# Will this change to a Trainium2 kernel pass its check?

The kernel runs 3 model parts in a row (starcoder3, gmlpb, pe) on the 8 cores of one Trainium2 chip. It is written with Tile and Bass and kept as a source tree under src/, which a build step joins into one file. The check builds it, runs it in the instruction-level simulator with the race detector on, and compares the outputs with a reference. The source before the change passes.

## The change

~~~diff
--- a/src/common/exchange.py
+++ b/src/common/exchange.py
@@ -1,10 +1,10 @@
 from contextlib import contextmanager
-from concourse import mybir
+from concourse import bass, mybir
 from concourse.libnrt import PhysicalAddress, get_dma_mask_from_physical, logical_to_physical_core_id
 from src.common.kern import CORES, EVERYONE
 class Meeting:
     def __init__(self, k, cc):
-        self.k, self.cc, self.turn = k, cc, 0
+        self.k, self.cc, self.turn, self.local, self.sources = k, cc, 0, cc.sems[-1], []
     def to_root(self, out, pieces):
         sem = self.cc.sems[self.turn]
         self.turn += 1
@@ -13,29 +13,35 @@
             places = [logical_to_physical_core_id(arm.logical - rank + r, arm.node_id_4) for r in range(CORES)]
             root = PhysicalAddress.from_phys(places[0], node_id=arm.node_id_4)
             masks = [get_dma_mask_from_physical(place, places[0]) for place in places]
-            target = dict(remote_sem=sem, pid=root.pnc, routing_id=root.rid, dma_engine_mask=masks[rank])
+            moves = []
             for piece, rows in pieces:
-                self.cc.remote_dma(piece(rank), rows, **target)
+                moves.append(([bass.Src(rows)], [bass.Dst(piece(rank), rid=root.rid, pnc=root.pnc, write_sem=sem.sem)]))
+            self.cc.remote_dma_fused([bass.RemoteDMATransfer(dma_engine_mask=masks[rank], pieces=moves)])
             if rank == 0:
-                arrivals = sum(bin(mask).count("1") for mask in masks) * len(pieces)
-                self.cc.wait_inc(sem, arrivals, acquire=[out])
-    def exchange(self, out, mine, whole=None, **pattern):
+                self.cc.wait_inc(sem, sum(bin(mask).count("1") for mask in masks), acquire=[out])
+    def exchange(self, out, mine, source=None, **pattern):
         sem = self.cc.sems[self.turn]
         self.turn += 1
-        n = self.cc.remote_dma_broadcast_einops(out, mine, remote_sem=sem, **pattern)
-        self.cc.wait_inc(sem, n, acquire=[out if whole is None else whole])
+        n = self.cc.remote_dma_broadcast_einops(out, mine, remote_sem=sem, local_sem=self.local, **pattern)
+        self.sources.append(mine if source is None else source)
+        self.cc.wait_inc(sem, n, acquire=[out])
+    def over(self):
+        if self.sources:
+            n = len(self.sources) * self.k.nc.gpsimd.remote_dma_broadcast_local_sem_inc
+            self.cc.wait_inc(self.local, n, acquire_for_writing=self.sources)
     def gather(self, out, mine, pattern):
         self.exchange(out, mine, repeat=pattern)
-    def scatter(self, out, mine, pattern):
-        self.exchange(out, mine, rearrange=pattern)
+    def scatter(self, out, mine, pattern, source=None):
+        self.exchange(out, mine, source, rearrange=pattern)
     def gather_turned(self, all_, own):
         self.gather(all_.rearrange("q c b t -> q c (b t)"), own[:].rearrange("q b t -> q (b t)"), "R q f -> S q R f")
     def scatter_rows(self, received, parts):
         self.scatter(received, parts, "R (S p) f -> S (R p) f")
 @contextmanager
 def meeting(k, outs, stream=None, n=None):
-    with k.tc.collective(replica_groups=EVERYONE, shared_outs=outs, sems=n or len(outs), stream=stream) as cc:
+    with k.tc.collective(replica_groups=EVERYONE, shared_outs=outs, sems=(n or len(outs)) + 1, stream=stream) as cc:
         one = Meeting(k, cc)
         yield one
         assert one.turn == (n or len(outs)), "a semaphore of the meeting is not used"
+        one.over()
 
--- a/src/common/flip.py
+++ b/src/common/flip.py
@@ -13,13 +13,16 @@
     if on_act:
         return k.ACT.mark(k.act.activation(out, in_, ACT.Identity, bias=bias, scale=gain))
     return k.DVE.mark(k.dve.tensor_scalar(out, in_, gain, bias, OP.mult, OP.add))
-def turn_rows(k, own, block, blocks, ready, gain, bias, banks, on_act=False):
+def turn_rows(k, own, block, blocks, ready, gain, bias, banks, on_act=False, tiles=None):
     rows, bank = own.shape[-1], banks.take(k.PE)
     k.PE.wait(ready)
     view, turned = flip(k, bank, [block(b) for b in blocks], k.mem["ident"][:], rows)
     (k.ACT if on_act else k.DVE).wait(turned)
     for i, b in enumerate(blocks):
-        point = affine_copy(k, on_act, own[:, i, :], view[:, i, :], gain(b), bias(b))
+        out, in_ = own[:, i, :], view[:, i, :]
+        if tiles:
+            out, in_ = out.rearrange("q (t p) -> q t p", t=tiles), in_.rearrange("q (p t) -> q t p", t=tiles)
+        point = affine_copy(k, on_act, out, in_, gain(b), bias(b))
     banks.free(point)
     return point
 
--- a/src/common/rows.py
+++ b/src/common/rows.py
@@ -1,7 +1,9 @@
 from concourse import bass
 P, OWN = 128, 16
 def own_rows(k, dram, cols):
-    return dram.rearrange("(t q) f -> t q f", q=P)[:, bass.ds(k.pid * OWN, OWN), cols]
+    return dram.rearrange("(t q) f -> q t f", q=P)[bass.ds(k.pid * OWN, OWN), :, cols]
+def own_tile(k, dram, t):
+    return dram[bass.ds(k.pid * OWN + P * t, OWN), :]
 def natural(by_core, first, n):
     cols = by_core[:, :, OWN * first : OWN * (first + n)]
     return cols.rearrange("q c (t p) -> q t c p", p=OWN)
--- a/src/starcoder3/kv.py
+++ b/src/starcoder3/kv.py
@@ -29,5 +29,5 @@
     m = k.mem
     own = m["sc_v_dup"][:].rearrange("r s d -> r (s d)").rearrange_multi_partition("(t p) f -> t p f", t=TILES)
     meet.scatter(m["sc_k_raw"][:], m["sc_k_dup"][:].rearrange("q s t -> q (s t)"), "R q (S t) -> S q R t")
-    meet.scatter(m["sc_v"][:], own, "R t p (S f) -> S (R p) t f")
+    meet.scatter(m["sc_v"][:], own, "R t p (S f) -> S (R p) t f", source=m["sc_v_dup"][:])
 
--- a/src/starcoder3/ln1.py
+++ b/src/starcoder3/ln1.py
@@ -20,7 +20,7 @@
                 x = piece(m[f"sc_x_{i // 2}"][:], i % 2)
                 scaled.append(center_scale(k, piece(n[:], i), x, m["small"][:, 48:50]))
             own, ready = m[f"sc_h_own{g}"], scaled[(tiles.stop - 1) // PIECE]
-            point = turn_rows(k, own, lambda b: block(n[:], b), tiles, ready, gain, bias, banks, on_act=g in (1, 3))
+            point = turn_rows(k, own, lambda b: block(n[:], b), tiles, ready, gain, bias, banks, g in (1, 3), TILES)
             k.over(point, f"sc_h_own{g}")
             first += blocks
         banks.over(k)
--- a/src/starcoder3/loads.py
+++ b/src/starcoder3/loads.py
@@ -1,5 +1,5 @@
-from src.common.rows import own_rows
-from src.starcoder3.config import A, B, P, PIECE, PIECES, TILES, WIDTH
+from src.common.rows import own_rows, own_tile
+from src.starcoder3.config import A, B, P, PIECE, PIECES, WIDTH
 def piece(dram, g):
     return dram[P * PIECE * g : P * PIECE * (g + 1), :].rearrange("(p j) f -> p j f", p=P)
 def whole(k, name, source):
@@ -33,10 +33,9 @@
 def w_down(k, b):
     return whole(k, f"sc_wdown{b}", k.ins["starcoder3_w_down"][P * b : P * b + P, :])
 def residual(k):
-    out, half = [], WIDTH // 2
+    out, x = [], k.ins["starcoder3_x"]
     for c in (A, B):
-        name, rows_ = f"sc_x1{c.name}", slice(16 * c.first, 16 * c.first + c.rows)
-        pairs = [(k.mem[name][:, half * i : half * i + half], k.mem[f"sc_x_{i}"][rows_, :]) for i in range(2)]
-        out.append((name, pairs, "sc_x_0", "sc_x_1"))
+        x1 = k.mem[f"sc_x1{c.name}"]
+        out.append((f"sc_x1{c.name}", [(x1[16 * n : 16 * n + 16, :], own_tile(k, x, t)) for n, t in enumerate(c.tiles)]))
     return out
 
~~~

## Review

The diff adds a shared local semaphore with deferred source release, a fused send to the root, and a residual load that no longer reads sc_x_0 and sc_x_1. Starting from the diff names residual, sc_x1, own_rows, meeting and turn_rows: which lines of src/ call or place them?

~~~text
$ grep -rnE 'residual\(|residual|sc_x1|sc_x_|own_rows|own_tile|meeting\(|turn_rows|to_root|\.scatter|\.gather|\.exchange\(' src
src/starcoder3/down.py:15:        meet.scatter_rows(k.mem[f"sc_{which}_recv{t}"][:], k.mem[f"sc_{which}_part{t}"][:])
src/starcoder3/down.py:19:    residual = [(shifted(k, c.rows, 16 * c.first, ROWS), m[f"sc_x1{c.name}"][:, cols]) for c in CHUNKS]
src/starcoder3/down.py:20:    psum, summed = add_parts(k, bank, received, ROWS, residual)
src/starcoder3/down.py:25:    x1 = m[f"sc_x1{chunk.name}"]
src/starcoder3/layer.py:13:from src.starcoder3 import attend, down, kv, ln1, loads, q, residual, up
src/starcoder3/layer.py:26:    with meeting(k, [m[f"sc_h{g}"][:] for g in range(LAST + 1)] + [m["sc_k_raw"][:], m["sc_v"][:]]) as meet:
src/starcoder3/layer.py:37:    k.stream.send(loads.residual(k))
src/starcoder3/layer.py:41:        residual.add_bias(k, c, "b_o")
src/starcoder3/layer.py:47:    with meeting(k, outs) as meet:
src/starcoder3/layer.py:51:            residual.collect_piece(k, A, j, woven.banks)
src/starcoder3/layer.py:60:        residual.norm(k, A)
src/starcoder3/layer.py:66:        residual.turn_and_send(k, A, meet, BANKS["turn_a"], last_pieces)
src/starcoder3/layer.py:72:        residual.add_bias(k, A, "b_down")
src/starcoder3/layer.py:77:        residual.turn_and_send(k, B, meet, BANKS["turn_b"])
src/starcoder3/layer.py:79:        residual.add_bias(k, B, "b_down")
src/starcoder3/layer.py:90:            residual.collect_piece(k, B, j, sums)
src/starcoder3/layer.py:92:    residual.norm(k, B)
src/starcoder3/layer.py:102:    with meeting(k, [m[f"sc_low_recv{t}"][:] for t in range(TILES)]) as meet:
src/starcoder3/kv.py:31:    meet.scatter(m["sc_k_raw"][:], m["sc_k_dup"][:].rearrange("q s t -> q (s t)"), "R q (S t) -> S q R t")
src/starcoder3/kv.py:32:    meet.scatter(m["sc_v"][:], own, "R t p (S f) -> S (R p) t f")
src/starcoder3/plan.py:10:        at(f"sc_x1{c.name}", [c.rows, WIDTH], BF16, s + 6144 * i, ("start", "end"))
src/starcoder3/plan.py:49:    at("sc_x_0", [ROWS, WIDTH // 2], BF16, RC, ("start", "sc_ln1"))
src/starcoder3/plan.py:50:    at("sc_x_1", [ROWS, WIDTH // 2], BF16, RB + 4 * SLOT, ("start", "sc_ln1"))
src/starcoder3/rest.py:51:            return k.mem[f"sc_x1{chunk.name}"][first : first + 16, :]
src/starcoder3/loads.py:1:from src.common.rows import own_rows
src/starcoder3/loads.py:9:    return [(f"sc_x_{i}", [(k.mem[f"sc_x_{i}"][:], own_rows(k, x, slice(half * i, half * i + half)))]) for i in range(2)]
src/starcoder3/loads.py:35:def residual(k):
src/starcoder3/loads.py:38:        name, rows_ = f"sc_x1{c.name}", slice(16 * c.first, 16 * c.first + c.rows)
src/starcoder3/loads.py:39:        pairs = [(k.mem[name][:, half * i : half * i + half], k.mem[f"sc_x_{i}"][rows_, :]) for i in range(2)]
src/starcoder3/loads.py:40:        out.append((name, pairs, "sc_x_0", "sc_x_1"))
src/starcoder3/attend.py:49:        meet.scatter_rows(k.mem[f"sc_recv{t}"][:], k.mem[f"sc_part{t}"][:])
src/starcoder3/ln1.py:2:from src.common.flip import flip, turn_rows
src/starcoder3/ln1.py:12:        row_stats(k, [lambda i=i: m[f"sc_x_{i // 3}"][:, 512 * (i % 3) : 512 * (i % 3) + 512] for i in range(6)], stats, mv)
src/starcoder3/ln1.py:20:                x = piece(m[f"sc_x_{i // 2}"][:], i % 2)
src/starcoder3/ln1.py:23:            point = turn_rows(k, own, lambda b: block(n[:], b), tiles, ready, gain, bias, banks, on_act=g in (1, 3))
src/starcoder3/ln1.py:39:        meet.gather_turned(k.mem[f"sc_h{g}"][:], k.mem[f"sc_h_own{g}"])
src/starcoder3/residual.py:2:from src.common.flip import turn_rows
src/starcoder3/residual.py:8:    x1, row = k.mem[f"sc_x1{chunk.name}"], k.ins["starcoder3_" + name][:].unsqueeze(0)
src/starcoder3/residual.py:12:    x1, stats = m[f"sc_x1{chunk.name}"], m["small"][0:rows, 16 + 6 * j : 22 + 6 * j]
src/starcoder3/residual.py:25:    x1, n, mv = k.mem[f"sc_x1{chunk.name}"], k.mem[f"sc_n2{chunk.name}"], k.mem["small"][:, 52:54]
(68 lines in all)
~~~

It showed layer.py lines 26, 47 and 102 opening meetings, plan.py 49-50 placing sc_x_0 and sc_x_1 until sc_ln1, and 28 more lines cut off. From the meeting lines: what happens in layer.py between opening and closing the meetings of lines 26 and 47?

~~~text
$ cat -n src/starcoder3/layer.py | sed -n '12,91p'
12	from src.pe import loads as pe_loads
13	from src.starcoder3 import attend, down, kv, ln1, loads, q, residual, up
14	from src.starcoder3.config import A, B, COLS, LAST, TILES, UP_BLOCKS
15	def first_loads(k):
16	    k.stream.send(loads.rows(k))
17	    k.side_stream.send([loads.affine(k), loads.vectors(k), loads.rotation(k), loads.bias_kv(k)])
18	    k.stream.send([load for g in range(4) for load in loads.w_kv(k, g)])
19	    k.stream.send([loads.w_q(k, g) for g in range(4)], max_dma_last_dim=768)
20	def other_vectors(k):
21	    name, dmas = k.vec.loads(1, gm_loads.vectors(k) + pe_loads.vectors(k))
22	    dmas += k.vec.own_loads(1, gm_loads.own_vectors(k), GM_BLOCKS, GM_OWN)
23	    k.stream.send([(name, dmas)] + gm_loads.biases(k))
24	def queries(k):
25	    m = k.mem
26	    with meeting(k, [m[f"sc_h{g}"][:] for g in range(LAST + 1)] + [m["sc_k_raw"][:], m["sc_v"][:]]) as meet:
27	        table(k, ACT.Exp)
28	        warm(k, 28, "start")
29	        ln1.affine(k)
30	        ln1.run(k)
31	        ln1.send(k, meet)
32	        kv.run(k)
33	        kv.send(k, meet)
34	        ln1.vectors(k)
35	        ln1.tables(k)
36	    k.stream.hold([f"sc_h{LAST}"])
37	    k.stream.send(loads.residual(k))
38	    k.stream.send([loads.w_o(k, h) for h in range(3)] + [loads.w_up(k, g) for g in range(3)])
39	    other_vectors(k)
40	    for c in (A, B):
41	        residual.add_bias(k, c, "b_o")
42	    q.run(k)
43	    k.stream.send([loads.w_up(k, 3)])
44	def attention(k):
45	    m, woven = k.mem, attend.Woven(k)
46	    outs = [m[f"sc_recv{t}"][:] for t in range(TILES)] + [m[f"sc_h2{c.name}{half}"][:] for c in (A, B) for half in range(2)]
47	    with meeting(k, outs) as meet:
48	        woven.run("sc_att0", 11)
49	        attend.send(k, meet, [0, 1])
50	        def sum_piece(mixed, j):
51	            residual.collect_piece(k, A, j, woven.banks)
52	        woven.run("sc_att1", 2)
53	        woven.extra = [lambda mixed, j=j: sum_piece(mixed, j) for j in range(COLS)]
54	        woven.parts.evacuate_by(("act",))
55	        woven.run("sc_att2", 1)
56	        attend.send(k, meet, [2])
57	        k.stream.hold(["sc_recv2"])
58	        k.stream.send([loads.w_down(k, b) for b in range(3)])
59	        woven.run("sc_att3", 2)
60	        residual.norm(k, A)
61	        woven.run("sc_att4", 1)
62	        parts = Parts(k, Ring(BANKS["rest"]), ("act",))
63	        def last_pieces(half):
64	            attend.project(k, parts, TILES - 1, half)
65	            parts.banks.over(k)
66	        residual.turn_and_send(k, A, meet, BANKS["turn_a"], last_pieces)
67	        with section(k, "sc_att5"):
68	            for j in range(2, COLS):
69	                attend.project(k, parts, TILES - 1, j)
70	            parts.banks.over(k)
71	        attend.send(k, meet, range(3, TILES))
72	        residual.add_bias(k, A, "b_down")
73	        gm_layer.vectors(k)
74	        up.blocks(k, A, 0)
75	        sum_b(k)
76	        up.blocks(k, A, 1, range(3))
77	        residual.turn_and_send(k, B, meet, BANKS["turn_b"])
78	        up.blocks(k, A, 1, range(3, UP_BLOCKS))
79	        residual.add_bias(k, B, "b_down")
80	    k.stream.hold(["sc_recv4"])
81	    k.stream.send([loads.w_down(k, b) for b in range(3, UP_BLOCKS)])
82	    gm_layer.weights(k)
83	    for b in range(2):
84	        gm_positions.permute(k, b)
85	def sum_b(k):
86	    table(k, ACT.Gelu_apprx_tanh)
87	    with section(k, "sc_sumB"):
88	        sums = Ring(BANKS["sums_b"])
89	        for j in range(COLS):
90	            residual.collect_piece(k, B, j, sums)
91	        sums.over(k)
~~~

Layer.py 47-79 holds one meeting over many engine steps, so the added closing wait at its end would release sources late; line 37 sends the residual loads after the hold on sc_h{LAST}. From plan.py 49-50 printed before: which address and interval does each sent source, sc_x1 and their neighbours have?

~~~text
$ cat -n src/starcoder3/plan.py | sed -n '1,75p'
1	from src.common.kern import BF16, F32
2	from src.starcoder3.config import A, B, CHUNKS, COLS, GROUPS, HALF, HEADS, KT, P, PIECE, PIECES, ROWS, TILES, TOKENS, UP_BLOCKS, WIDTH
3	SLOT = 6144
4	RA, RB, RC, RD, RE, RF, S = 0, 31232, 61952, 92672, 129536, 147968, 166400
5	def place(k, s):
6	    at = k.mem.place
7	    weights(at)
8	    first_norm(at)
9	    for i, c in enumerate(CHUNKS):
10	        at(f"sc_x1{c.name}", [c.rows, WIDTH], BF16, s + 6144 * i, ("start", "end"))
11	    s += 12288
12	    at("sc_bias_kv", [1, 512], BF16, s, ("start", "sc_kv"))
13	    places = {"bias0": s, "att": s + 4096, "mix": s + 16640, "h2own": s + 20480, "end": s + 24320}
14	    attention(at, places)
15	    for h in range(2):
16	        at(f"sc_h2A_own{h}", [128, HALF, A.rows], BF16, places["bias0"] + 2048 + 768 * h, ("sc_collectA", "sc_upA"))
17	        own = places["end"] + 3200 if h else places["h2own"] + 2560
18	        at(f"sc_h2B_own{h}", [128, HALF, B.rows], BF16, own, ("sc_collectA", "sc_upA"))
19	        at(f"sc_h2A{h}", [128, 8, HALF, A.rows], BF16, RA + 6400 * h, ("sc_collectA", "sc_upA"))
20	        at(f"sc_h2B{h}", [128, 8, HALF, B.rows], BF16, RA + 12800 + 9216 * h, ("sc_collectA", "sc_upB"))
21	    at("sc_hidA", [128, UP_BLOCKS, 256], BF16, places["att"], ("sc_upA", "gm_1"))
22	    at("sc_hidB", [128, UP_BLOCKS, 384], BF16, places["att"] + 3072, ("sc_upA", "pe_in"))
23	    at("sc_n2A", [A.rows, WIDTH], BF16, RB, ("sc_collectA", "sc_collectA"))
24	    at("sc_n2B", [48, WIDTH], BF16, RB + SLOT, ("sc_collectA", "sc_upA"))
25	    for t in range(TILES):
26	        at(f"sc_part{t}", [128, WIDTH], BF16, RB + SLOT * t, ("sc_att", "sc_att" if t < 2 else "sc_collectA"))
27	        at(f"sc_recv{t}", [128, WIDTH], BF16, RC + SLOT * t, ("sc_att", "sc_collectA"))
28	        at(f"sc_low_part{t}", [128, 512], BF16, RB + SLOT * t, ("sc_upB", "gm_0"))
29	        at(f"sc_low_recv{t}", [128, 512], BF16, RC + SLOT * t, ("sc_upA", "gm_0"))
30	        at(f"sc_high_part{t}", [128, 512 * (COLS - 1)], BF16, RB + SLOT * t + 1024, ("gm_0", "pe_in"))
31	        at(f"sc_high_recv{t}", [128, 512 * (COLS - 1)], BF16, RD + 5120 * t, ("gm_0", "end"))
32	    at("sc_affine", [128, 4, KT], F32, places["end"] + 2560, ("start", "sc_upA"))
33	    at("vec_rows1", [128, 128], BF16, places["end"] + 2944, ("start", "sc_upA"))
34	    at("sc_affine_raw", [4 * PIECES, P * PIECE], BF16, RC + 4 * SLOT + 1280, ("start", "sc_ln1"))
35	    at("sc_y0", [ROWS, 512], BF16, places["end"], ("gm_0", "end"))
36	    return places
37	def weights(at):
38	    for g in range(4):
39	        at(f"sc_wk{g}", [128, 6, 256], BF16, RB + SLOT * g, ("start", "sc_kv"))
40	        at(f"sc_wv{g}", [128, 6, 256], BF16, RB + SLOT * g + 3072, ("start", "sc_kv"))
41	        at(f"sc_wq{g}", [128, 6, 384], BF16, RE + 4608 * g, ("start", "sc_q"))
42	        at(f"sc_wup{g}", [128, 6, 768], BF16, RD + 9216 * g, ("sc_att" if g == 3 else "start", "sc_upB"))
43	    for h in range(HEADS):
44	        at(f"sc_wo{h}", [128, WIDTH], BF16, RF + SLOT * h, ("start", "sc_collectA"))
45	    for b in range(UP_BLOCKS):
46	        base, first = (RE, "sc_att") if b < 3 else (RF, "sc_upA")
47	        at(f"sc_wdown{b}", [128, WIDTH], BF16, base + SLOT * (b % 3), (first, "gm_1"))
48	def first_norm(at):
49	    at("sc_x_0", [ROWS, WIDTH // 2], BF16, RC, ("start", "sc_ln1"))
50	    at("sc_x_1", [ROWS, WIDTH // 2], BF16, RB + 4 * SLOT, ("start", "sc_ln1"))
51	    at("sc_n", [ROWS, WIDTH], BF16, RC + SLOT, ("start", "sc_ln1"))
52	    own, slots = RC + 2 * SLOT, (RA, RA + 6400, RA + 12800, RA + 22016, RD + 27648)
53	    for g, n in enumerate(GROUPS):
54	        at(f"sc_h_own{g}", [128, n, ROWS], BF16, own, ("start", "sc_kv"))
55	        at(f"sc_h{g}", [128, 8, n, ROWS], BF16, slots[g], ("start", "sc_q"))
56	        own += 160 * n
57	    at("sc_k_rows", [ROWS, 256], BF16, RC + 2 * SLOT + 3840, ("start", "sc_kv"))
58	    at("sc_k_dup", [128, 8, ROWS], BF16, RC + 2 * SLOT + 4352, ("start", "sc_kv"))
59	    at("sc_v_dup", [ROWS, 8, 128], BF16, RC + 3 * SLOT, ("start", "sc_kv"))
60	    at("sc_rot_raw", [128, 2, TILES, 64], BF16, RC + 3 * SLOT + 2048, ("start", "sc_ln1"))
61	    at("vec_rows0", [128, 128], BF16, RC + 3 * SLOT + 4608, ("start", "sc_q"))
62	    at("sc_k_raw", [128, 8, ROWS], BF16, RC + 4 * SLOT, ("start", "sc_q"))
63	def attention(at, places):
64	    s = places["att"]
65	    at("sc_q", [128, HEADS, TOKENS], BF16, s, ("sc_q", "sc_att"))
66	    at("sc_kT", [128, TOKENS], BF16, s + 3840, ("sc_q", "sc_att"))
67	    at("sc_v", [128, TILES, 128], BF16, s + 5120, ("sc_kv", "sc_att"))
68	    for i in range(3):
69	        at(f"sc_p{i}", [128, 512], BF16, s + 6400 + 1024 * i, ("sc_att", "sc_att"))
70	        at(f"sc_pT{i}", [128, 512], BF16, s + 9472 + 1024 * i, ("sc_att", "sc_att"))
71	        at(f"sc_raw{i}", [128, 384], BF16, s + 6400 + 768 * i, ("sc_q", "sc_q"))
72	    for i in range(4):
73	        at(f"sc_turn{i}", [128, 384], BF16, s + 8704 + 768 * i, ("sc_q", "sc_q"))
74	    at("sc_mix", [128, HEADS, TOKENS], BF16, places["mix"], ("sc_att", "sc_collectA"))
75	    at("sc_cos", [128, TOKENS], BF16, places["h2own"], ("start", "sc_q"))
~~~

Plan.py 23-26 puts sc_n2A at RB on sc_part0 and sc_n2B at RB+SLOT on sc_part1, all used inside the meeting of layer.py 47-79; sc_recv0 lies at RC on sc_x_0. Where in src/common are place, over, send and hold defined?

~~~text
$ grep -rnE 'def (place|over|send|hold|collect_piece|norm|turn_and_send|section|end|start|free|mark|wait|__getitem__|residual|release)\b|^class |acquire|release' src/common
src/common/parts.py:1:class Parts:
src/common/kern.py:9:class Engine:
src/common/kern.py:20:class Kern:
src/common/kern.py:41:    def over(self, points, *names):
src/common/arena.py:20:class Placed:
src/common/arena.py:23:    def __getitem__(self, key):
src/common/arena.py:26:class Arena:
src/common/arena.py:32:    def place(self, name, shape, dtype, offset, life):
src/common/arena.py:41:    def __getitem__(self, name):
src/common/stream.py:1:class Stream:
src/common/stream.py:6:    def hold(self, names):
src/common/stream.py:13:    def send(self, loads, **how):
src/common/order.py:2:class Line:
src/common/order.py:6:    def mark(self, instruction):
src/common/order.py:10:    def wait(self, *points):
src/common/order.py:18:class Ring:
src/common/order.py:26:    def free(self, points, at=None):
src/common/order.py:28:    def over(self, k):
src/common/order.py:33:def section(k, name):
src/common/setup.py:6:def place(k, offset):
src/common/root.py:2:class Output:
src/common/root.py:6:    def send(self, meet):
src/common/root.py:12:class LastOutput:
src/common/root.py:15:    def send(self, meet, i):
src/common/rope.py:2:class Rotation:
src/common/rope.py:5:    def start(self, psum, ready, bias, scale):
src/common/vectors.py:2:class Vectors:
src/common/attention.py:3:class Tile:
src/common/attention.py:7:class Attention:
src/common/attention.py:57:    def over(self):
src/common/exchange.py:5:class Meeting:
src/common/exchange.py:21:                self.cc.wait_inc(sem, arrivals, acquire=[out])
src/common/exchange.py:26:        self.cc.wait_inc(sem, n, acquire=[out if whole is None else whole])
~~~

It gave Arena.place and __getitem__ at arena.py 32 and 41, Kern.over at kern.py 41, Stream.send at stream.py 13. From arena.py 20-41: does an overlapping placement only get checked against static lives, or does it allocate a tile that waits for the release of the earlier owner?

~~~text
$ cat -n src/common/arena.py | sed -n '1,70p'
1	import math
2	from concourse import mybir
3	from src.stages import WHEN
4	SLAB = 207 * 1024
5	BANKS = {
6	    "scores": (0, 1),
7	    "turned": (2, 3),
8	    "mixed": 4,
9	    "beside": (5, 6, 7),
10	    "first_norm": (0, 1, 2, 3, 4),
11	    "queries": (0, 1, 2, 3, 4, 5),
12	    "rotation": (6, 7),
13	    "turn_a": (1, 2, 3),
14	    "hidden": (0, 1, 2, 3, 4, 5),
15	    "sums_b": (6, 7),
16	    "turn_b": (0, 1, 6, 7),
17	    "low": (4, 5, 6),
18	    "rest": (6, 7),
19	}
20	class Placed:
21	    def __init__(self, name, handle, touch):
22	        self.name, self.handle, self.touch, self.shape = name, handle, touch, handle.shape
23	    def __getitem__(self, key):
24	        self.touch(self.name, self.handle)
25	        return self.handle[key]
26	class Arena:
27	    def __init__(self, nc, touch):
28	        self.nc, self.touch = nc, touch
29	        self.base = -(-nc.sbuf_base // 32) * 32
30	        nc.alloc_sbuf_tensor("arena", [128, SLAB], mybir.dt.uint8)
31	        self.placed, self.tensors = [], {}
32	    def place(self, name, shape, dtype, offset, life):
33	        size, life = math.prod(shape[1:]) * mybir.dt.size(dtype), (WHEN[life[0]], WHEN[life[1]])
34	        assert offset % 32 == 0 and offset + size <= SLAB, (name, offset, size)
35	        for other, at, length, lives in self.placed:
36	            apart = at + length <= offset or offset + size <= at or lives[1] < life[0] or life[1] < lives[0]
37	            assert apart, f"{name} {offset, size, life} meets {other} {at, length, lives}"
38	        self.placed.append((name, offset, size, life))
39	        handle = self.nc.alloc_sbuf_tensor_at(name, list(shape), dtype, offset=self.base + offset)
40	        self.tensors[name] = Placed(name, handle, self.touch)
41	    def __getitem__(self, name):
42	        return self.tensors[name]
~~~

Arena.py 34-37 asserts alignment, size and that address ranges or stages are apart, and line 39 allocates at a fixed offset; indexing a placed tensor calls touch at line 24, whose definition is not in this file. From kern.py 41 and the touch passed to Arena: what does touch do, what does over release, and what waits for an earlier owner of the same bytes?

~~~text
$ cat -n src/common/kern.py | sed -n '1,75p'
1	from concourse import mybir
2	from src.common.arena import Arena
3	from src.common.order import Line
4	BF16, F32 = mybir.dt.bfloat16, mybir.dt.float32
5	OP, ACT = mybir.AluOpType, mybir.ActivationFunctionType
6	AX = mybir.AxisListType
7	CORES = 8
8	EVERYONE = [list(range(CORES))]
9	class Engine:
10	    def __init__(self, k, engine, line):
11	        self.k, self.engine, self.line = k, engine, line
12	    def __getattr__(self, name):
13	        method = getattr(self.engine, name)
14	        def call(*args, **kwargs):
15	            for operand in (*args, *kwargs.values()):
16	                if hasattr(operand, "tensor"):
17	                    self.k.users.setdefault(operand.tensor.name, set()).add(self.line)
18	            return method(*args, **kwargs)
19	        return call
20	class Kern:
21	    def __init__(self, tc, ins, outs):
22	        self.tc, self.nc, self.ins, self.outs = tc, tc.nc, ins, outs
23	        nc = tc.nc
24	        self.pid = nc.sync.partition_id()
25	        self.section_id, self.touched, self.listed, self.users = 0, None, None, {}
26	        self.mem = Arena(nc, self.touch)
27	        self.banks = [nc.alloc_psum_tensor(f"bank{i}", [128, 512], F32) for i in range(8)]
28	        engines = (("pe", nc.tensor), ("act", nc.scalar), ("dve", nc.vector), ("pool", nc.gpsimd))
29	        self.lines = [Line(self, engine, name + "_line") for name, engine in engines]
30	        self.PE, self.ACT, self.DVE, self.POOL = self.lines
31	        self.pe, self.act, self.dve, self.pool = (Engine(self, line.engine, line) for line in self.lines)
32	        self.sp = nc.sync
33	    def touch(self, name, tensor):
34	        if self.touched is not None:
35	            self.touched[name] = tensor
36	    def ends(self, tensor):
37	        lines = self.users.get(tensor[:].tensor.name, ())
38	        if not lines or any(not line.count for line in lines):
39	            lines = self.lines
40	        return [(line, line.count) for line in lines if line.count]
41	    def over(self, points, *names):
42	        points = points if isinstance(points, list) else [points]
43	        if all(point[2] == self.section_id for point in points):
44	            for name in names:
45	                self.listed[name] = points
46	    def affine(self, name, tile):
47	        i = ("g_a", "b_a", "g_m", "b_m").index(name)
48	        return self.mem["sc_affine"][:, i, tile : tile + 1]
49	    def bank(self, i):
50	        self.touch(i, self.banks[i])
51	        return self.banks[i][:]
52	    def bank16(self, i):
53	        return self.bank(i).bitcast(BF16)
~~~

Besides Kern, the library must show how a passed local_sem changes a send and what acquire_for_writing does. From the names local_sem and acquire_for_writing of the diff: which files and lines of lib/concourse define them?

~~~text
$ grep -rnE 'local_sem\b|acquire_for_writing|def (remote_dma\w*|wait_inc|collective)\b' lib/concourse
(library or docs, not printed)
~~~

Kern.py 33-45 shows that touch records tensors and over records points under their names; no wait there covers an earlier owner. The library hits named open_sends.py 1-2, where a send with a semaphore of the kernel may still read the descriptor rings. From there: when does Tile order or refuse a later write to such a send's source?

~~~text
$ cat -n lib/concourse/open_sends.py | sed -n '1,70p'
(library or docs, not printed)
~~~

For the sends that the file checks (lines 4-6), the file refuses a program that resets the rings while a send counting on a semaphore of the kernel may still read them, since for a reset Tile awaits its own completion semaphores alone; memory reuse was not answered. Layer.py 60 and 66 name residual.norm and turn_and_send: does residual.py write sc_n2A inside the meeting?

~~~text
$ cat -n src/starcoder3/residual.py | sed -n '1,60p'
1	from src.common.collect import add_parts
2	from src.common.flip import turn_rows
3	from src.common.kern import OP
4	from src.common.norm_rows import center_scale, inverse_root
5	from src.common.order import Ring, section
6	from src.starcoder3.config import HALF, PIECE, WIDTH, block, piece
7	def add_bias(k, chunk, name):
8	    x1, row = k.mem[f"sc_x1{chunk.name}"], k.ins["starcoder3_" + name][:].unsqueeze(0)
9	    k.pool.dma_start(out=x1[:], in_=row.to_broadcast([chunk.rows, WIDTH]), accum_op=OP.add, max_dma_last_dim=3072)
10	def collect_piece(k, chunk, j, banks):
11	    m, rows, cols, bank = k.mem, chunk.rows, slice(512 * j, 512 * j + 512), banks.take(k.PE)
12	    x1, stats = m[f"sc_x1{chunk.name}"], m["small"][0:rows, 16 + 6 * j : 22 + 6 * j]
13	    psum, summed = add_parts(k, bank, [m[f"sc_recv{t}"][:, cols] for t in chunk.tiles], rows, [])
14	    k.DVE.wait(summed)
15	    banks.free(k.DVE.mark(k.dve.tensor_tensor(x1[:, cols], psum, x1[:, cols], OP.add)))
16	    k.DVE.wait_own()
17	    k.DVE.mark(k.dve.bn_stats(stats, x1[:, cols]))
18	def norm(k, chunk):
19	    rows, mv = chunk.rows, k.mem["small"][:, 52:54]
20	    with section(k, f"sc_norm{chunk.name}"):
21	        k.DVE.mark(k.dve.bn_aggr(mv[:rows, :], k.mem["small"][:rows, 16:52].rearrange("p (n s) -> p n s", s=6)))
22	        k.DVE.wait_own()
23	        inverse_root(k, mv[:rows, 1:2])
24	def scale(k, chunk, half):
25	    x1, n, mv = k.mem[f"sc_x1{chunk.name}"], k.mem[f"sc_n2{chunk.name}"], k.mem["small"][:, 52:54]
26	    return [center_scale(k, piece(n[:], g), piece(x1[:], g), mv) for g in (2 * half, 2 * half + 1)]
27	def turn(k, chunk, half, ready, banks):
28	    own, n, points = k.mem[f"sc_h2{chunk.name}_own{half}"], k.mem[f"sc_n2{chunk.name}"], []
29	    gain, bias = (lambda b: k.affine("g_m", b)), (lambda b: k.affine("b_m", b))
30	    for i in range(2):
31	        blocks, out = range(HALF * half + PIECE * i, HALF * half + PIECE * (i + 1)), own[:, PIECE * i : PIECE * (i + 1), :]
32	        points.append(turn_rows(k, out, lambda b: block(n[:], b), blocks, ready[i], gain, bias, banks, on_act=i == 0))
33	    k.over(points, f"sc_h2{chunk.name}_own{half}")
34	def turn_and_send(k, chunk, meet, free, pieces=lambda half: None):
35	    name, banks = chunk.name, Ring(free)
36	    for half in range(2):
37	        with section(k, f"sc_turn{name}{half}"):
38	            scaled = scale(k, chunk, half)
39	            pieces(half)
40	            turn(k, chunk, half, scaled, banks)
41	            banks.over(k)
42	        meet.gather_turned(k.mem[f"sc_h2{name}{half}"][:], k.mem[f"sc_h2{name}_own{half}"])
~~~

Yes: residual.py 38 scales into sc_n2A from line 26 and line 42 sends afterwards, while the closing wait comes only after layer.py 79. The library hits also pointed to tile_rust.pyi 672 and 828: does Tile hold a later write to a source until the send ends when local_sem is given, or only until it is triggered?

~~~text
$ cat -n lib/concourse/tile_rust.pyi | sed -n '800,860p'
(library or docs, not printed)
~~~

Tile_rust.pyi 826-829 says that strict_bb_all_engine_barrier and a Sync add_manual_dep do not cover the completion of a send with local_sem; it was silent on ordinary dependencies. The library hits also gave bass_interp.py 1549: what retires such a send's read for the race detector, its own local_sem wait alone or also an arrival?

~~~text
$ cat -n lib/concourse/bass_interp.py | sed -n '1530,1600p'
(library or docs, not printed)
~~~

Bass_interp.py 1548-1550 covers an access to a receiving core's memory for which that core has no announcing semaphore: it is retired by the local_sem of the sender once the count of the sender's group is full; the local source was not covered there. Starting from local_sem and acquire_for_writing in the diff: what do the docs say must order a source's rewrite, and does the build refuse one that comes earlier?

~~~text
$ grep -rnE 'local_sem|acquire_for_writing' docs
(library or docs, not printed)
~~~

The docs grep showed in 02-tile.md 319 that a Sync add_manual_dep and tc.strict_bb_all_engine_barrier() do not cover the completion of a send with local_sem, and no line there mentions a build refusal of an early rewrite. That point, the meetings that call to_root, and the row order of attention's readers stay unread. What does the check of the changed kernel report?

## Verdict

1. The change gives each broadcast of a meeting one shared local semaphore and announces its count in Meeting.over, after the body of the meeting.
2. Before, exchange passed no local_sem; Tile likely waited for its own completion before a source was rewritten.
3. Weighs most: plan.py 23 and 26 put sc_n2A and sc_part0 both at RB, and plan.py 24 and 26 put sc_n2B and sc_part1 both at RB+SLOT. arena.py 35-37 lets addresses overlap if the stages are apart. layer.py 49 sends sc_part0 and sc_part1; line 66 reaches residual.py 26, which scales into sc_n2A, and line 77 into sc_n2B. The wait comes after layer.py 79. tile_rust.pyi 828 and 02-tile.md 319 say that strict_bb_all_engine_barrier and a Sync add_manual_dep do not cover the completion of such a send. residual.py 13 needs arrivals in sc_recv, which likely do not prove that this core's own sends have ended. It fires: data race.
4. Row order: own_rows now puts the core's 16 positions first and the tile second, ln1 passes TILES to turn_rows, and residual.py 32 keeps the default, so the norm is likely consistent.
5. Residual from DRAM: layer.py 37 sends it, but Stream's handling of the shorter tuple was not read; open, lighter.
6. Fused to_root count per mask, and a ring reset refused by open_sends.py: open, lighter.

Forecast: data race.

## The check

~~~text
tile_stack_starcoder3_gmlpb_pe.py: 50 modules, 1861 lines
E   concourse.bass_interp.WorkerRaceCondition: Worker process crashed during simulation: 1 (exit code 1), 2 (exit code 1), 3 (exit code 1), 4 (exit code 1), 5 (exit code 1), 6 (exit code 1), 7 (exit code 1), 8 (exit code 1)
E   Worker 1 raised bass_rust.RaceCondition: Single-core race (core 0)
E   WRITE(timed_kernel/sc_n2A_185) without proper synchronization with prior op READ(timed_kernel/sc_part0_187) that updates collective_9_88 to 16, but this WRITE only waited on collective_9_88 >= 0. The prior op reads the source of core 0's remote-DMA group 9: 8 of 8 directions arrived; core 0 semaphore 124: arrival value 22, this WRITE is ordered after 32; core 5 semaphore 124: arrival value 22, this WRITE is ordered after 16; core 1 semaphore 124: arrival value 22, this WRITE is ordered after 16; core 6 semaphore 124: arrival value 22, this WRITE is ordered after 16; core 3 semaphore 124: arrival value 22, this WRITE is ordered after 16; core 2 semaphore 124: arrival value 22, this WRITE is ordered after 16; core 7 semaphore 124: arrival value 22, this WRITE is ordered after 16; core 4 semaphore 124: arrival value 22, this WRITE is ordered after 16 (semaphore values counted in increments since the start of the program).
E   Prior Instruction I-1344 :  PL RemoteDMABroadcastHostgenTriggerAnt wait:S[monotonic_255]>=R[Pool_monotonic_255_cnt] out=[dt.bfloat16@timed_kernel/sc_recv0_188_set:[[3072, 128], [1, 3072]]] in=[dt.bfloat16@timed_kernel/sc_part0_187_set:[[3072, 128], [1, 3072]]] contiguous_bytes=6144 remote_sem=124 remote_sem_name=collective_0_88 local_sem_update=SyncUpdate(sync_type='semaphore', id=133, ant_name='collective_9_88', update_mode='sem-add-imm', update_value=16, update_reg=None) src_stride_d=4194304 src_stride_i=262144 src_stride_j=0 dst_stride_s=4194304 dst_stride_i=262144 dst_stride_j=0 dim_i=16 dim_j=1 dst_shared=False cce=0 cce_dtype=0 replica_group_size=8 port_peer_only=False  layer=timed_kernel
E   Current Instruction I-1617 : DVE TensorScalarPtr wait:S[dve_line]>=124 out=[dt.bfloat16@timed_kernel/sc_n2A_185_set:[[3072, 32], [1, 768]]] in=[dt.bfloat16@timed_kernel/sc_x1A_153_set:[[3072, 32], [1, 768]], dt.float32@timed_kernel/small_106_set+52:[[64, 32], [1, 1]], dt.float32@timed_kernel/small_106_set+53:[[64, 32], [1, 1]]] op0=AluOpType.subtract reverse0=False op1=AluOpType.mult reverse1=False apply_transpose=False is_tensor_scalar_addr=False is_scalar_tensor_tensor=False is_tensor_tensor_scan=False negate_second_output=False  update:S[dve_line]++1 layer=timed_kernel
E   Prior READ AP: PhysicalAccessPattern(ap=[[3072, 16], [1, 3072]], offset=0, dtype=dt.bfloat16, dynamic_ap_info=None, memref='timed_kernel/sc_part0_187', memsetref='timed_kernel/sc_part0_187_set', shape_register=None, bass_ap=None)
E   Current WRITE AP: PhysicalAccessPattern(ap=[[3072, 32], [1, 768]], offset=0, dtype=dt.bfloat16, dynamic_ap_info=None, memref='timed_kernel/sc_n2A_185', memsetref='timed_kernel/sc_n2A_185_set', shape_register=None, bass_ap=None)
E   Shadow view of prior READ:765
E   Shadow view of current WRITE:853
E   Prior Instruction Traceback:
E     File "test_sim_stack_starcoder3_gmlpb_pe.py", line 1161, in test_tile_stack_starcoder3_gmlpb_pe
E       _rtest()
E     File "test_sim_stack_starcoder3_gmlpb_pe.py", line 867, in test_tile_stack_starcoder3_gmlpb_pe
E       _ret = tile_stack_starcoder3_gmlpb_pe_kernel(tc, ins, outs)
E     File "src/main.py:7, in tile_stack_starcoder3_gmlpb_pe_kernel
E       schedule__run(common_kern__Kern(tc, ins, outs))
E     File "src/schedule.py:17, in schedule__run
E       schedule__program(k)
E     File "src/schedule.py:25, in schedule__program
E       starcoder3_layer__attention(k)
E     File "src/starcoder3/layer.py:49, in starcoder3_layer__attention
E       starcoder3_attend__send(k, meet, [0, 1])
E     File "src/starcoder3/attend.py:49, in starcoder3_attend__send
E       meet.scatter_rows(k.mem[f"sc_recv{t}"][:], k.mem[f"sc_part{t}"][:])
E     File "src/common/exchange.py:39, in scatter_rows
E       self.scatter(received, parts, "R (S p) f -> S (R p) f")
E     File "src/common/exchange.py:35, in scatter
E       self.exchange(out, mine, source, rearrange=pattern)
E     File "src/common/exchange.py:25, in exchange
E       n = self.cc.remote_dma_broadcast_einops(out, mine, remote_sem=sem, local_sem=self.local, **pattern)
E     File "concourse/tile.py", line 989, in remote_dma_broadcast_einops
E     File "concourse/bass.py", line 830, in remote_dma_broadcast_einops
E   Current Instruction Traceback:
E     File "test_sim_stack_starcoder3_gmlpb_pe.py", line 1161, in test_tile_stack_starcoder3_gmlpb_pe
E       _rtest()
E     File "test_sim_stack_starcoder3_gmlpb_pe.py", line 867, in test_tile_stack_starcoder3_gmlpb_pe
E       _ret = tile_stack_starcoder3_gmlpb_pe_kernel(tc, ins, outs)
E     File "src/main.py:7, in tile_stack_starcoder3_gmlpb_pe_kernel
...
E     File "src/common/kern.py:18, in call
E       return method(*args, **kwargs)
E   caused by RuntimeError: in instruction I-1617: OpDebugInfo(OpDebugInfoData { op_name: None, tensorizer_id: None, filename: Some("tile_stack_starcoder3_gmlpb_pe.py"), lineno: Some(116), bass_funcname: Some("common_kern__Engine.__getattr__.<locals>.call"), kernel_name: Some("test_tile_stack_starcoder3_gmlpb_pe:timed_kernel"), 
E   (The other workers' errors are in this exception's `raised`, and on stderr.)
1 failed
~~~

## Finding the cause

The check answered with a data race: DVE writes sc_n2A in I-1617 while Pool's send I-1344 may read sc_part0, whose local count of 16 on collective_9_88 this write does not await. The traceback points to tile.py 989. From the names wait_inc and local_sem: which lines of lib/concourse/tile.py define the wait and its counting?

~~~text
$ grep -rnE 'def wait_inc|local_sem|acquire_for_writing|def remote_dma|class .*Collective' lib/concourse/tile.py
(library or docs, not printed)
~~~

The grep pointed to the class text at tile.py 603-680 and to wait_inc at 727-801, with the local slot rules at 632-652. From there: may one local slot be waited for twice in one block?

~~~text
$ cat -n lib/concourse/tile.py | sed -n '624,703p'
(library or docs, not printed)
~~~

The class text at tile.py 632-654 says that nothing may be sent on a local slot after a wait that Pool does not execute, so a count of that kind in the middle, with sends on the shared slot still to come, is barred. To see which other sends rely on the shared slot: where does src/ open meetings and send?

~~~text
$ grep -rnE 'meeting\(|\.(gather|scatter|gather_turned|scatter_rows|exchange|to_root)\(|whole=|def vectors|WHEN|remote_dma|collective\(' src
src/stages.py:3:WHEN = {name: i for i, name in enumerate(STAGES)}
src/starcoder3/down.py:15:        meet.scatter_rows(k.mem[f"sc_{which}_recv{t}"][:], k.mem[f"sc_{which}_part{t}"][:])
src/starcoder3/layer.py:26:    with meeting(k, [m[f"sc_h{g}"][:] for g in range(LAST + 1)] + [m["sc_k_raw"][:], m["sc_v"][:]]) as meet:
src/starcoder3/layer.py:47:    with meeting(k, outs) as meet:
src/starcoder3/layer.py:102:    with meeting(k, [m[f"sc_low_recv{t}"][:] for t in range(TILES)]) as meet:
src/starcoder3/kv.py:31:    meet.scatter(m["sc_k_raw"][:], m["sc_k_dup"][:].rearrange("q s t -> q (s t)"), "R q (S t) -> S q R t")
src/starcoder3/kv.py:32:    meet.scatter(m["sc_v"][:], own, "R t p (S f) -> S (R p) t f", source=m["sc_v_dup"][:])
src/starcoder3/loads.py:10:def vectors(k):
src/starcoder3/attend.py:49:        meet.scatter_rows(k.mem[f"sc_recv{t}"][:], k.mem[f"sc_part{t}"][:])
src/starcoder3/ln1.py:34:def vectors(k):
src/starcoder3/ln1.py:39:        meet.gather_turned(k.mem[f"sc_h{g}"][:], k.mem[f"sc_h_own{g}"])
src/starcoder3/residual.py:42:        meet.gather_turned(k.mem[f"sc_h2{name}{half}"][:], k.mem[f"sc_h2{name}_own{half}"])
src/pe/layer.py:17:        meet.scatter_rows(k.mem[f"pe_recv{t}"][:], k.mem[f"pe_part{t}"][:])
src/pe/layer.py:23:    with meeting(k, [m["pe_h"][:], y1.all[:]]) as meet:
src/pe/layer.py:28:        meet.gather_turned(m["pe_h"][:], m["pe_h_own"])
src/pe/layer.py:39:    with meeting(k, recv + [m["pe_h2"][:], high[0].all[:], *k.rest.buffers(range(3, 5))]) as meet:
src/pe/layer.py:53:        meet.gather_turned(m["pe_h2"][:], m["pe_h2_own"])
src/pe/layer.py:56:    with meeting(k, recv + [high[1].all[:]] + [half[:] for half in halves]) as meet:
src/pe/loads.py:2:def vectors(k):
src/common/arena.py:3:from src.stages import WHEN
src/common/arena.py:33:        size, life = math.prod(shape[1:]) * mybir.dt.size(dtype), (WHEN[life[0]], WHEN[life[1]])
src/common/root.py:8:        meet.to_root(self.all[:], pieces)
src/common/root.py:19:        meet.to_root(buffer[:], pieces)
src/common/exchange.py:19:            self.cc.remote_dma_fused([bass.RemoteDMATransfer(dma_engine_mask=masks[rank], pieces=moves)])
src/common/exchange.py:25:        n = self.cc.remote_dma_broadcast_einops(out, mine, remote_sem=sem, local_sem=self.local, **pattern)
src/common/exchange.py:30:            n = len(self.sources) * self.k.nc.gpsimd.remote_dma_broadcast_local_sem_inc
src/common/exchange.py:33:        self.exchange(out, mine, repeat=pattern)
src/common/exchange.py:35:        self.exchange(out, mine, source, rearrange=pattern)
src/common/exchange.py:37:        self.gather(all_.rearrange("q c b t -> q c (b t)"), own[:].rearrange("q b t -> q (b t)"), "R q f -> S q R f")
src/common/exchange.py:39:        self.scatter(received, parts, "R (S p) f -> S (R p) f")
src/common/exchange.py:41:def meeting(k, outs, stream=None, n=None):
src/common/exchange.py:42:    with k.tc.collective(replica_groups=EVERYONE, shared_outs=outs, sems=(n or len(outs)) + 1, stream=stream) as cc:
src/gmlpb/layer.py:10:def vectors(k):
src/gmlpb/layer.py:25:    meet.gather(m[f"gm_h{b}"][:], m["gm_h_own"][:], "R q b t -> S q b R t")
src/gmlpb/layer.py:32:    meet.gather(all_.rearrange("p c t s -> p c (t s)"), stats, "R p f -> S p R f")
src/gmlpb/layer.py:42:        meet.scatter_rows(m[f"gm_recv{b}{t}"][:], m[f"gm_part{t}"][:])
src/gmlpb/layer.py:48:    with meeting(k, outs) as meet:
src/gmlpb/loads.py:3:def vectors(k):
~~~

The grep listed the sends; layer.py 42 of src/gmlpb sends gm_part{t} into gm_recv{b}{t}, so one source name may be sent for two values of b in one meeting. Does the code around it write gm_part{t} again before that meeting ends?

~~~text
$ cat -n src/gmlpb/layer.py | sed -n '8,85p'
8	from src.pe import layer as pe_layer
9	from src.pe.config import SCALE
10	def vectors(k):
11	    with section(k, "gm_vectors"):
12	        turn_vectors(k, 1, 5, scaled=[("pe_b_q", SCALE)])
13	def weights(k):
14	    for b in range(2):
15	        k.stream.send(loads.w_in(k, b) + loads.w_out(k, b) + [loads.positions(k, b)])
16	    k.stream.send(loads.late_biases(k))
17	def buffers(k, b):
18	    m = k.mem
19	    return [m[f"gm_h{b}"][:], m[f"gm_allstats{b}"][:]] + [m[f"gm_recv{b}{t}"][:] for t in range(TILES)]
20	def block(k, b, x, meet, late):
21	    m = k.mem
22	    rows.stats(k, b, x)
23	    k.rest.fill("gm_norm")
24	    rows.turn(k, b, x)
25	    meet.gather(m[f"gm_h{b}"][:], m["gm_h_own"][:], "R q b t -> S q b R t")
26	    rows.add_bias(k, b, x)
27	    k.rest.fill("gm_h")
28	    if b == 0:
29	        positions.constants(k, 1)
30	    features.gates(k, b)
31	    stats, all_ = m["gm_stats"][:].rearrange("p t s -> p (t s)"), m[f"gm_allstats{b}"][:]
32	    meet.gather(all_.rearrange("p c t s -> p c (t s)"), stats, "R p f -> S p R f")
33	    late()
34	    features.values(k, b)
35	    if b:
36	        enter.tables(k)
37	    k.rest.fill("gm_stats")
38	    features.normalize(k, b)
39	    features.mix(k, b)
40	    features.output(k, b)
41	    for t in range(TILES):
42	        meet.scatter_rows(m[f"gm_recv{b}{t}"][:], m[f"gm_part{t}"][:])
43	    k.rest.fill("gm_parts")
44	def run(k):
45	    m = k.mem
46	    low = Output(k, "y0_low", lambda t: m["sc_y0"][16 * t : 16 * t + 16, :], 512, k.outs[0][:, 0:512], range(5))
47	    outs = buffers(k, 0) + buffers(k, 1) + k.rest.buffers(range(3)) + [low.all[:]]
48	    with meeting(k, outs) as meet:
49	        block(k, 0, lambda: m["sc_y0"][0:ROWS, :], meet, lambda: low.send(meet))
50	        pe_layer.early_loads(k)
51	        rows.collect(k, 0, "gm_x")
52	        block(k, 1, lambda: m["gm_x"][:], meet, lambda: k.rest.send(meet, range(3)))
53	    return low
~~~

Those lines run blocks 0 and 1 in one meeting and reuse gm_h_own by name; the write of gm_part{t} is not shown. The message also weighs arrivals: sc_n2A is ordered after 16 at the other cores where 22 was needed. How does attend.py around line 49 issue the send of sc_part0, and what would select that tile?

~~~text
$ cat -n src/starcoder3/attend.py | sed -n '1,60p'
1	from src.common.arena import BANKS
2	from src.common.attention import Attention, Tile
3	from src.common.order import Ring
4	from src.common.parts import Parts
5	from src.common.weave import run as run_woven
6	from src.common.weave import weave
7	from src.starcoder3.config import COLS, HEADS, P, TILES, WINDOW_TILES
8	OUT = BANKS["mixed"]
9	def query_tile(k, t, head):
10	    m, first = k.mem, max(0, t - WINDOW_TILES + 1)
11	    n, bank = t - first + 1, OUT
12	    return Tile(
13	        query=lambda: m["sc_q"][:, head, P * t : P * t + P],
14	        keys=lambda: m["sc_kT"][:, P * first : P * t + P],
15	        masks=[(n - 1, "causal")] + ([(0, "window")] if n == WINDOW_TILES else []),
16	        value=lambda j: m["sc_v"][:, first + j, :],
17	        n=n,
18	        out=lambda: k.bank(bank)[:, P * head : P * head + P],
19	        bank=bank,
20	        last=head == HEADS - 1,
21	    )
22	def project(k, parts, t, j, ready=None):
23	    m, cols = k.mem, slice(512 * j, 512 * j + 512)
24	    pairs = [(m["sc_mix"][:, h, P * t : P * t + P], m[f"sc_wo{h}"][:, cols]) for h in range(HEADS)]
25	    parts.group(f"sc_part{t}", m[f"sc_part{t}"][:, cols], pairs, ready)
26	class Woven:
27	    def __init__(self, k):
28	        self.k, self.extra = k, []
29	        weights, turned = Ring([f"sc_p{i}" for i in range(3)]), Ring([f"sc_pT{i}" for i in range(3)])
30	        self.att = Attention(k, Ring(BANKS["scores"]), weights, turned, Ring(BANKS["turned"]), k.mem["small"])
31	        self.banks = Ring(BANKS["beside"])
32	        self.parts = Parts(k, self.banks)
33	        steps = [query_tile(k, t, head) for t in range(TILES) for head in range(HEADS)]
34	        self.it = weave(k, self.att, steps, HEADS, self.mixed_out, self.pieces)
35	    def pieces(self, i):
36	        late = i - HEADS - 2
37	        if late < 0:
38	            return []
39	        t, first = late // HEADS, 2 * (late % HEADS)
40	        work = [lambda mixed, j=j: project(self.k, self.parts, t, j, mixed[t]) for j in (first, first + 1)]
41	        return work + [self.extra.pop(0) for _ in range(min(2, len(self.extra)))]
42	    def mixed_out(self, t):
43	        psum = self.k.bank(OUT)[:, 0 : P * HEADS].rearrange("q (h t) -> q h t", h=HEADS)
44	        return self.k.mem["sc_mix"][:, :, P * t : P * t + P], psum
45	    def run(self, name, iterations):
46	        run_woven(self.k, name, self.att, self.banks, iterations, self.it, "sc_mix")
47	def send(k, meet, tiles):
48	    for t in tiles:
49	        meet.scatter_rows(k.mem[f"sc_recv{t}"][:], k.mem[f"sc_part{t}"][:])
50	assert COLS == 6
~~~

Attend.py 48-49 loops over tile numbers, so t selects the source sc_part0. Plan.py 24 also lays sc_n2B on sc_part1, written after the sends of layer.py 66 and 71. Layer.py iterates chunks A and B: which tiles belong to A, so that later arrivals could prove that sc_part1 has landed?

~~~text
$ grep -rnE 'Chunk|CHUNKS|^A\b|^B\b|tiles|rows|HALF|TILES' src/starcoder3/config.py
6:TILES, WINDOW_TILES = 5, 4
12:HALF = KT // 2
14:ROWS = 16 * TILES
15:class Chunk:
18:        self.size, self.rows = P * n, 16 * n
19:        self.tiles = range(first, first + n)
22:A, B = Chunk("A", 0, 2), Chunk("B", 2, 3)
23:CHUNKS = (A, B)
24:def piece(rows, g):
25:    return rows[:, P * PIECE * g : P * PIECE * (g + 1)]
26:def block(rows, b):
27:    return piece(rows, b // PIECE).rearrange("r (p j) -> r j p", j=PIECE)[:, b % PIECE, :]
~~~

Config.py 19 and 22 give A the tiles 0 and 1, so later arrivals likely cover sc_part1 before sc_n2B is written, and sc_part0 is the source whose rewrite comes too early. This patch sends sc_part0 without the shared local slot. Does the check still report a race on sc_n2A, or on another source?

The race detector names DVE's write of sc_n2A (I-1617) against the read of sc_part0 by Pool's send I-1344, whose completion adds 16 to collective_9_88; the write waited for 0. Plan.py 23 and 26 put both tensors at RB. The changed exchange.py 25 passes local_sem, and tile.py 636-639 says that Tile then tracks nothing about completion; Meeting.over announces the count after layer.py 79, behind residual.py 26. The other sources may rest on arrivals, which the detector weighs too. Here the seven other cores reach 22 at sc_recv0's semaphore, while the write is ordered after 16 there. Tile.py 653-654 bars further sends on the shared slot after a wait_inc on it that Pool does not execute, so sc_part0's send goes back to Tile's own completion semaphore.

~~~diff
--- a/src/common/exchange.py
+++ b/src/common/exchange.py
@@ -19,11 +19,13 @@
             self.cc.remote_dma_fused([bass.RemoteDMATransfer(dma_engine_mask=masks[rank], pieces=moves)])
             if rank == 0:
                 self.cc.wait_inc(sem, sum(bin(mask).count("1") for mask in masks), acquire=[out])
-    def exchange(self, out, mine, source=None, **pattern):
+    def exchange(self, out, mine, source=None, tracked=False, **pattern):
         sem = self.cc.sems[self.turn]
         self.turn += 1
-        n = self.cc.remote_dma_broadcast_einops(out, mine, remote_sem=sem, local_sem=self.local, **pattern)
-        self.sources.append(mine if source is None else source)
+        local = None if tracked else self.local
+        n = self.cc.remote_dma_broadcast_einops(out, mine, remote_sem=sem, local_sem=local, **pattern)
+        if not tracked:
+            self.sources.append(mine if source is None else source)
         self.cc.wait_inc(sem, n, acquire=[out])
     def over(self):
         if self.sources:
@@ -31,12 +33,12 @@
             self.cc.wait_inc(self.local, n, acquire_for_writing=self.sources)
     def gather(self, out, mine, pattern):
         self.exchange(out, mine, repeat=pattern)
-    def scatter(self, out, mine, pattern, source=None):
-        self.exchange(out, mine, source, rearrange=pattern)
+    def scatter(self, out, mine, pattern, source=None, tracked=False):
+        self.exchange(out, mine, source, tracked, rearrange=pattern)
     def gather_turned(self, all_, own):
         self.gather(all_.rearrange("q c b t -> q c (b t)"), own[:].rearrange("q b t -> q (b t)"), "R q f -> S q R f")
-    def scatter_rows(self, received, parts):
-        self.scatter(received, parts, "R (S p) f -> S (R p) f")
+    def scatter_rows(self, received, parts, tracked=False):
+        self.scatter(received, parts, "R (S p) f -> S (R p) f", tracked=tracked)
 @contextmanager
 def meeting(k, outs, stream=None, n=None):
     with k.tc.collective(replica_groups=EVERYONE, shared_outs=outs, sems=(n or len(outs)) + 1, stream=stream) as cc:
--- a/src/starcoder3/attend.py
+++ b/src/starcoder3/attend.py
@@ -46,6 +46,6 @@
         run_woven(self.k, name, self.att, self.banks, iterations, self.it, "sc_mix")
 def send(k, meet, tiles):
     for t in tiles:
-        meet.scatter_rows(k.mem[f"sc_recv{t}"][:], k.mem[f"sc_part{t}"][:])
+        meet.scatter_rows(k.mem[f"sc_recv{t}"][:], k.mem[f"sc_part{t}"][:], tracked=t == 0)
 assert COLS == 6
 
~~~

The kernel likely passes: Tile makes the write of sc_n2A wait for the end of sc_part0's send, and the closing count shrinks by that one source. The open risk is a further early rewrite of a source, such as gm_h_own in block 1, if arrivals do not cover it.

~~~text
tile_stack_starcoder3_gmlpb_pe.py: 50 modules, 1863 lines
Relative error of output 0 in the simulator: 5.286e-03
Relative error of output 1 in the simulator: 7.846e-03
Relative error of output 2 in the simulator: 8.315e-03
1 passed
~~~

The fix was run again with one part left out at a time (lines of the changed kernel):
- src/common/exchange.py:22: needed; without it: E   NameError: name 'tracked' is not defined
- src/common/exchange.py:25: needed; without it: E   concourse.bass_interp.WorkerRaceCondition: Worker process crashed during simulation: 1 (exit code 1), 2 (exit code 1), 3 (exit code 1), 4 (exit code 1), 5 (exit code 1), 6 (exit code 1), 7 (exit c
- src/common/exchange.py:34: needed; without it: E   TypeError: common_exchange__Meeting.scatter() got an unexpected keyword argument 'tracked'
- src/common/exchange.py:38: needed; without it: E   TypeError: common_exchange__Meeting.scatter_rows() got an unexpected keyword argument 'tracked'
- src/starcoder3/attend.py:49: needed; without it: E   concourse.bass_interp.WorkerRaceCondition: Worker process crashed during simulation: 1 (exit code 1), 2 (exit code 1), 3 (exit code 1), 4 (exit code 1), 5 (exit code 1), 6 (exit code 1), 7 (exit c

## Why

In the changed src/common/exchange.py each broadcast passes local_sem, and Meeting.over announces that slot's count after the meeting's body. The TileCollectiveContext text in lib/concourse/tile.py says that with local_sem Tile does not track the send's completion. src/starcoder3/plan.py puts sc_part0 and sc_n2A both at RB; layer.py line 66 rewrites these bytes before the announcement after line 79. RaceCondition names DVE's write of sc_n2A against the send's read of sc_part0, with collective_9_88 awaited at 0, not 16. With only sc_part0's send taken off the slot the check passed. The other broadcasts stayed on it; the runs do not isolate what ordered later writes to their sources.

Here the rewrite of sc_part0's bytes held with its send on Tile's own completion semaphore, and failed with that send on a slot announced after the rewrite.

Read before the verdict: src/starcoder3/layer.py:12-91, src/starcoder3/plan.py:1-75, src/common/arena.py:1-70, src/common/kern.py:1-75, lib/concourse/open_sends.py:1-70, src/starcoder3/residual.py:1-60, lib/concourse/tile_rust.pyi:800-860, lib/concourse/bass_interp.py:1530-1600.
